# Will this change to a Trainium2 kernel pass its check?

The kernel runs 3 model parts in a row (nomic, lumina, bloom560) on the 8 cores of one Trainium2 chip. It is written with Tile and Bass and kept as a source tree under src/, which a build step joins into one file. The check builds it, runs it in the instruction-level simulator with the race detector on, and compares the outputs with a reference. The source before the change passes.

## The change

~~~diff
--- a/src/common/attention.py
+++ b/src/common/attention.py
@@ -69,11 +69,12 @@
             mark = core.on_act(out, in_, "Copy", (done,))
         slot.give(mark)
         self.rows_ready = mark
-    def run(self, between=()):
-        units = self.heads * self.per_head
+    def begin(self):
         jobs, rows = self._feed(0)
         for f, *a in jobs + [rows]:
             f(*a)
+    def run(self):
+        units = self.heads * self.per_head
         exps, n = {}, self.tiles
         later = {}
         for u in range(units):
@@ -81,24 +82,22 @@
                 step = kt + LAG if u == 0 else max(kt + LAG, RESUME + kt // 2)
                 later.setdefault(u * n + step, []).append((u, kt))
         for u in range(units):
-            if u < len(between) and between[u]:
-                between[u]()
             self.rows_ready.wait(self.core.nc.tensor)
             jobs, rows = self._feed(u + 1) if u + 1 < units else ([], None)
-            at = {min(i * (n - 3) // max(len(jobs), 1), n - 3): [] for i in range(len(jobs))}
+            at = {}
             for i, job in enumerate(jobs):
-                at[min(i * (n - 3) // len(jobs), n - 3)].append(job)
+                at.setdefault(i * (n - 3) // len(jobs), []).append(job)
             for kt in range(n):
                 self._scores(u, kt, exps)
                 for pu, pkt in later.get(u * n + kt, []):
                     self._product(pu, pkt, exps)
+                if u and kt == 1:
+                    self._invert(u - 1)
                 if u and kt == 2:
-                    self._invert(u - 1)
+                    self._scale(u - 1)
                 for f, *a in at.get(kt, []):
                     f(*a)
-                if u and kt == 3:
-                    self._scale(u - 1)
-                if rows and kt == n - 1:
+                if rows and kt == n - 2:
                     rows[0](*rows[1:])
         for step in range(units * n, units * n + n):
             for pu, pkt in later.get(step, []):
--- a/src/common/exchange.py
+++ b/src/common/exchange.py
@@ -1,8 +1,17 @@
 from concourse import bass
 from src.common.sems import Mark
-from src.common.topology import RANKS, address, engine_masks, rank_of
+from src.common.topology import RANKS, address, die, engine_masks, rank_of
+ROWS = 4
+PIECES = 255
 def _ones(masks):
     return sum(bin(m).count("1") for m in masks)
+def _start(ap):
+    return ap.start_partition() if str(ap.space).endswith("SB") or "SBUF" in str(ap.space) else 0
+def _pieces(dst, src, engine, engines, turn):
+    at = _start(dst) or _start(src)
+    runs = sorted(range(engine, src.shape[0] // ROWS, engines), key=lambda j: ((at // ROWS + j) >> 4, (at // ROWS + j) & 7))
+    first = int(len(runs) * (turn + engine // 8 / 2)) % len(runs)
+    return [([src[ROWS * j:ROWS * (j + 1)]], dst[ROWS * j:ROWS * (j + 1)]) for j in runs[first:] + runs[:first]]
 class Post:
     def __init__(self, count, left, moves, after):
         self.count, self.left, self.after = count, left, after
@@ -16,7 +25,7 @@
         self.mark = Mark(count, count.n)
         self.mark.left = Mark(left, left.n)
     def _spread(self, most):
-        self.masks = [engine_masks(r, [m[0] for m in self.moves[r]], most) for r in range(RANKS)]
+        self.masks = [engine_masks(r, [(m[0], m[2].shape[0] // ROWS) for m in self.moves[r]], most) for r in range(RANKS)]
         self.own = [_ones(masks) for masks in self.masks]
         self.came = [0] * RANKS
         for moves, masks in zip(self.moves, self.masks):
@@ -24,17 +33,28 @@
                 self.came[to] += _ones([mask])
     def _even(self):
         return len(set(self.came) - {0}) == 1 and len(set(self.own) - {0}) == 1
+    def _turn(self, r, to):
+        senders = [s for s in range(RANKS) if any(m[0] == to for m in self.moves[s])]
+        targets = sorted({m[0] for m in self.moves[r]})
+        return (senders.index(r) + targets.index(to)) % len(senders) / len(senders)
     def emit(self, pool, arm):
         r = rank_of(arm)
         for m in self.after:
             pool.wait_ge(m.count.sem, m.n)
-        transfers = []
-        for (to, dst, src), mask in zip(self.moves[r], self.masks[r]):
+        batch, n = [], 0
+        for (to, dst, src), mask in sorted(zip(self.moves[r], self.masks[r]), key=lambda m: die(m[0][0]) == die(r)):
             pa = address(arm, to)
-            transfers.append(bass.RemoteDMATransfer(
-                dma_engine_mask=mask, srcs=[src], dsts=[bass.Dst(dst, rid=pa.rid, pnc=pa.pnc, write_sem=self.count.sem)]))
-        if transfers:
-            pool.remote_dma_fused(transfers, local_sem=self.left.sem)
+            engines = [e for e in range(16) if mask >> e & 1]
+            if n + src.shape[0] // ROWS > PIECES:
+                pool.remote_dma_fused(batch, local_sem=self.left.sem)
+                batch, n = [], 0
+            for i, e in enumerate(engines):
+                pieces = [(s, [bass.Dst(d, rid=pa.rid, pnc=pa.pnc, write_sem=self.count.sem)])
+                          for s, d in _pieces(dst, src, i, len(engines), self._turn(r, to))]
+                batch.append(bass.RemoteDMATransfer(dma_engine_mask=1 << e, pieces=pieces))
+                n += len(pieces)
+        if batch:
+            pool.remote_dma_fused(batch, local_sem=self.left.sem)
         else:
             pool.sem_inc(self.left.sem, max(self.own))
         if not self.came[r]:
--- a/src/common/topology.py
+++ b/src/common/topology.py
@@ -4,13 +4,13 @@
 def die(rank):
     return rank // 4
 def engine_masks(rank, targets, most=16):
-    far = [i for i, t in enumerate(targets) if die(t) != die(rank)]
+    far = [i for i, (t, _) in enumerate(targets) if die(t) != die(rank)]
     near = [i for i in range(len(targets)) if i not in far]
     masks = [0] * len(targets)
     for who, engines in ((far, FAR), (near, NEAR if far else NEAR + FAR)):
         share = min(len(engines) // len(who), most) if who else 0
         for n, i in enumerate(who):
-            masks[i] = sum(1 << e for e in engines[n * share:(n + 1) * share])
+            masks[i] = sum(1 << e for e in engines[n * share:n * share + min(share, targets[i][1])])
             assert masks[i], (rank, targets)
     return masks
 def rank_of(arm):
--- a/src/lumina/attention.py
+++ b/src/lumina/attention.py
@@ -7,12 +7,15 @@
     for view, value in constants(t["l_KT"], t["l_QT"], t["l_V"]):
         after = [exchange.chore(lambda pool, view=view, value=value: pool.memset(view, value), after)]
     return after[0]
-def attend(core):
+def prepare(core):
     t = core.t
     att = Attention(core, t["l_att_at"], HEADS, T, UNIT, T, rows_on_dve=False)
     def dest(h, cols):
         return t["l_mixA"][64 * h:64 * (h + 1), cols] if h < 2 else t["l_mixB"][:, cols]
     att.bind(t["l_KT"], t["l_QT"], t["l_V"], dest, core.banks.wide(0, 2), core.banks.ring(4, 5, 6), core.banks.slot[7])
+    att.begin()
+    return att
+def attend(core, att):
     att.run()
     core.banks.unwide(att.wide, 0, 2)
     return att.scaled
--- a/src/nomic/attention.py
+++ b/src/nomic/attention.py
@@ -7,12 +7,15 @@
         core.pool.mark().wait(pool)
         mark = core.on_pool(pool.memset(view, value))
     return mark
-def attend(core):
+def prepare(core):
     t = core.t
     att = Attention(core, t["n_att_at"], HEADS, OWN, UNIT, T, rows_on_dve=True)
     def dest(h, cols):
         return t["n_mixA"][64 * h:64 * (h + 1), cols] if h < 2 else t["n_mixB"][:, cols]
     att.bind(t["n_KT"], t["n_QT"], t["n_V"], dest, core.banks.wide(0, 2), core.banks.ring(4, 5, 6), core.banks.slot[7])
+    att.begin()
+    return att
+def attend(core, att):
     att.run()
     core.banks.unwide(att.wide, 0, 2)
     return att.scaled
--- a/src/nomic/plan.py
+++ b/src/nomic/plan.py
@@ -21,6 +21,7 @@
     a.take("n_mixB", [64, OWN], BF16, (N_ATT, N_OUT))
     a.take("n_x1_main", [128, D], BF16, (N_OUT, N_FIN))
     a.take("n_x1_rest", [REST, D], BF16, (N_OUT, N_FIN))
+    core.t["n_att_at"] = Region(core, a.at, a.at + 7680, (N_QKV, N_ATT))
     a.take("n_x1T", [128, 4, KD, BLOCK], BF16, (N_OUT, N_FFN))
     a.take("n_rs_main", [128, 3, D], BF16, (N_FFN, N_FIN))
     a.take("n_rs_rest", [128, D], BF16, (N_FFN, N_FIN))
@@ -35,7 +36,6 @@
     k.take("n_KT", [128, HEADS, T], BF16)
     k.take("n_QT", [128, HEADS, OWN], BF16)
     k.take("n_V", [128, T // 128, HEADS, 128], BF16)
-    core.t["n_att_at"] = Region(core, F1, WO, (N_ATT, N_ATT))
     f = Region(core, F1, WO, (N_FIN, L_OUT))
     f.take("n_y_main", [128, D], BF16)
     f.take("n_y_rest", [REST, D], BF16)
--- a/src/schedule.py
+++ b/src/schedule.py
@@ -54,21 +54,22 @@
     ready = prep.tables(core)
     prep.turn_x(core, turn, range(5, 10))
     prep.turn_tables(core, turn, ready)
+    core.params.turn(core.banks.slot[5])
     l_prep.turn(core, turn, l_prep.spread(core))
     core.mark_all(pe, v)
     rope = Rope(core, core.t["n_rope_at"], UNIT, "halves", core.banks.ring(0, 1), core.banks.ring(2, 3))
     core.stream.need(pe, "w_kA", "w_qA", "w_B")
     rope.run([n_qkv.keys_a(core, c) for c in range(4)] + [n_qkv.queries_a(core, c) for c in range(2)]
              + [n_qkv.single_b(core, c) for c in range(4)])
-    core.params.turn(core.banks.slot[6])
+    core.dve.mark().wait(pe)
+    padded.wait(pe)
+    scond = l_mod.condition(core)
+    core.pin_table()
+    att = n_att.prepare(core)
     n_qkv.values(core, core.banks.ring(4, 5))
-    core.params.ready.wait(act)
-    scond = l_mod.condition(core)
-    core.mark_all(pe, v, act)
-    padded.wait(pe)
     l_in.weights(core, "l_wo", "lumina_w_o", core.now(), 4)
-    core.pin_table()
-    scaled = n_att.attend(core)
+    core.act.mark().wait(pe)
+    scaled = n_att.attend(core, att)
     arrived = n_att.send(core, exchange, scaled)
     tiles = n_out.project(core, arrived)
     l_mod.matvec(core, range(5), scond)
@@ -127,15 +128,16 @@
     xn_came.wait(pe)
     v.wait_ge(xn_came.count.sem, xn_came.n)
     rope = Rope(core, core.t["l_rope_at"], L_UNIT, "pairs", core.banks.ring(0, 1), core.banks.ring(2, 3), core.banks.ring(4, 5))
-    rope.run(l_qkv.jobs(core))
+    rope.run(l_qkv.jobs(core)).wait(pe)
+    core.l_padded.wait(pe)
+    att = l_att.prepare(core)
     l_qkv.values(core, core.banks.ring(6, 7))
-    core.mark_all(pe, v, act)
-    core.l_padded.wait(pe)
+    core.act.mark().wait(pe)
     cache = b_cache.Cache(core)
     for piece in range(2):
         cache.load(piece, core.now())
     b_cache.values(core, core.now())
-    scaled = l_att.attend(core)
+    scaled = l_att.attend(core, att)
     arrived = l_att.send(core, exchange, scaled)
     core.mark_all(pe, v, act)
     x2 = l_out.project(core, arrived)
~~~

## Review

The change splits the attention start into begin, rewrites the exchange into pieces, and moves n_att_at in nomic/plan.py. This read asks what Attention in src/common/attention.py does at start and in run.

~~~text
$ cat -n src/common/attention.py | sed -n '1,80p'
1	from concourse import mybir
2	from src.common.banks import BANK
3	from src.common.core import BF16, F32
4	from src.common.mm import accumulate
5	from src.common.sems import Ring, Slot
6	SCALE = 0.125
7	MAXROWS = slice(64, 66)
8	LAG, RESUME = 2, 5
9	def constants(KT, QT, V):
10	    return [(KT[64:128, :, :], 0.0), (QT[64:128, :, :], 0.0), (V[:, :, :, 64:128], 1.0), (KT[MAXROWS, :, :], -1.0)]
11	class Attention:
12	    def __init__(self, core, region, heads, queries, unit, keys, rows_on_dve):
13	        self.core, self.heads, self.queries, self.unit, self.keys = core, heads, queries, unit, keys
14	        self.tiles, self.per_head = keys // 128, queries // unit
15	        self.width = keys // (2 * -(-keys // (2 * BANK)))
16	        self.parts = keys // (2 * self.width)
17	        self.rows_on_dve = rows_on_dve
18	        qt = queries // 128
19	        self.part = region.take("att_part", [128, heads * qt, self.parts], F32)
20	        self.top = region.take("att_top", [128, heads * qt], F32)
21	        self.split = region.take("att_split", [128, heads * qt, 2], BF16)
22	        self.probs = Ring(Slot(region.take(f"att_p{i}", [128, unit], BF16)) for i in range(7))
23	        self.sums = Slot(region.take("att_sums", [64, unit], F32))
24	    def bind(self, KT, QT, V, dest, wide, narrow, product):
25	        self.KT, self.QT, self.V, self.dest = KT, QT, V, dest
26	        self.wide, self.narrow, self.product = wide, narrow, product
27	    def _feed(self, u):
28	        h, j = divmod(u, self.per_head)
29	        first, last = -(-j * self.unit // 128), -(-(j + 1) * self.unit // 128)
30	        jobs = [(self._job, h, q, p) for q in range(first, last) for p in range(self.parts)]
31	        return jobs, (self._rows, h, first, last)
32	    def _job(self, h, q, p):
33	        core, w, v = self.core, self.width, self.core.nc.vector
34	        slot = self.wide.next()
35	        pair = slot.take(core.nc.tensor)
36	        lhsT = self.QT[:, h, 128 * q:128 * (q + 1)]
37	        for b in range(2):
38	            at = (2 * p + b) * w
39	            inst = accumulate(core, pair[:, b, 0:w], [(lhsT, self.KT[:, h, at:at + w])])
40	        done = core.pe.by(inst)
41	        done.wait(v)
42	        col = h * (self.queries // 128) + q
43	        mark = core.dve.by(v.tensor_reduce(self.part[:, col, p:p + 1], pair[:, :, 0:w], mybir.AxisListType.XY, mybir.AluOpType.max))
44	        slot.give(mark)
45	    def _rows(self, h, first, last):
46	        core, v, pe = self.core, self.core.nc.vector, self.core.nc.tensor
47	        base = h * (self.queries // 128)
48	        cols = slice(base + first, base + last)
49	        core.dve.mark().wait(v)
50	        top = self.part[:, cols, 0]
51	        if self.parts > 1:
52	            top = self.top[:, cols]
53	            core.dve.by(v.tensor_reduce(top, self.part[:, cols, :], mybir.AxisListType.X, mybir.AluOpType.max)).wait(v)
54	        core.dve.by(v.tensor_copy(self.split[:, cols, 0], top)).wait(v)
55	        ready = core.dve.by(v.tensor_sub(self.split[:, cols, 1], top, self.split[:, cols, 0]))
56	        slot = self.wide.next()
57	        pair = slot.take(pe)
58	        ready.wait(pe)
59	        for q in range(first, last):
60	            at = 128 * (q - first)
61	            inst = core.nc.tensor.matmul(pair[0:2, 0, at:at + 128], lhsT=self.split[:, base + q, :], rhs=core.c["ident"],
62	                                         start=True, stop=True)
63	        done = core.pe.by(inst)
64	        out, in_ = self.QT[MAXROWS, h, 128 * first:128 * last], pair[0:2, 0, 0:128 * (last - first)]
65	        if self.rows_on_dve:
66	            done.wait(v)
67	            mark = core.dve.by(v.tensor_copy(out, in_))
68	        else:
69	            mark = core.on_act(out, in_, "Copy", (done,))
70	        slot.give(mark)
71	        self.rows_ready = mark
72	    def run(self, between=()):
73	        units = self.heads * self.per_head
74	        jobs, rows = self._feed(0)
75	        for f, *a in jobs + [rows]:
76	            f(*a)
77	        exps, n = {}, self.tiles
78	        later = {}
79	        for u in range(units):
80	            for kt in range(n):
~~~

This read asks how src/common/exchange.py counts engines and arrivals before the change, for the piece counts of the new code.

~~~text
$ cat -n src/common/exchange.py | sed -n '1,80p'
1	from concourse import bass
2	from src.common.sems import Mark
3	from src.common.topology import RANKS, address, engine_masks, rank_of
4	def _ones(masks):
5	    return sum(bin(m).count("1") for m in masks)
6	class Post:
7	    def __init__(self, count, left, moves, after):
8	        self.count, self.left, self.after = count, left, after
9	        self.moves = [moves(r) for r in range(RANKS)]
10	        self._spread(16)
11	        if not self._even():
12	            self._spread(min(_ones([m]) for masks in self.masks for m in masks))
13	            assert self._even(), (self.came, self.own)
14	        count.n += max(self.came)
15	        left.n += max(self.own)
16	        self.mark = Mark(count, count.n)
17	        self.mark.left = Mark(left, left.n)
18	    def _spread(self, most):
19	        self.masks = [engine_masks(r, [m[0] for m in self.moves[r]], most) for r in range(RANKS)]
20	        self.own = [_ones(masks) for masks in self.masks]
21	        self.came = [0] * RANKS
22	        for moves, masks in zip(self.moves, self.masks):
23	            for (to, _, _), mask in zip(moves, masks):
24	                self.came[to] += _ones([mask])
25	    def _even(self):
26	        return len(set(self.came) - {0}) == 1 and len(set(self.own) - {0}) == 1
27	    def emit(self, pool, arm):
28	        r = rank_of(arm)
29	        for m in self.after:
30	            pool.wait_ge(m.count.sem, m.n)
31	        transfers = []
32	        for (to, dst, src), mask in zip(self.moves[r], self.masks[r]):
33	            pa = address(arm, to)
34	            transfers.append(bass.RemoteDMATransfer(
35	                dma_engine_mask=mask, srcs=[src], dsts=[bass.Dst(dst, rid=pa.rid, pnc=pa.pnc, write_sem=self.count.sem)]))
36	        if transfers:
37	            pool.remote_dma_fused(transfers, local_sem=self.left.sem)
38	        else:
39	            pool.sem_inc(self.left.sem, max(self.own))
40	        if not self.came[r]:
41	            pool.sem_inc(self.count.sem, max(self.came))
42	class Chore:
43	    def __init__(self, count, build, after):
44	        self.count, self.build, self.after = count, build, after
45	        count.n += 1
46	        self.mark = Mark(count, count.n)
47	    def emit(self, pool, arm):
48	        for m in self.after:
49	            pool.wait_ge(m.count.sem, m.n)
50	        self.build(pool).then_inc(self.count.sem, 1)
51	class Exchange:
52	    def __init__(self, core):
53	        self.core, self.items = core, []
54	    def post(self, name, moves, after=()):
55	        p = Post(self.core.count(name), self.core.count(name + "_left"), moves, list(after))
56	        self.items.append(p)
57	        return p.mark
58	    def chore(self, build, after=()):
59	        c = Chore(self.core.pool, build, list(after))
60	        self.items.append(c)
61	        return c.mark
62	    def emit(self):
63	        pool = self.core.nc.gpsimd
64	        counts = {id(p.left): p.left for p in self.items if isinstance(p, Post)}
65	        for arm in pool.switch_core_id(n=256):
66	            for item in self.items:
67	                item.emit(pool, arm)
68	            for left in counts.values():
69	                pool.wait_ge(left.sem, left.n)
~~~

Post.emit gave one transfer per move; _rows ends with mark rows_ready, and wide slots order tensor and vector. Hazards named: partition rows lost in pieces of ROWS=4, uneven arrivals, SBUF overlap of n_att_at, lost act waits. This read asks how run orders exps, products, invert and scale.

~~~text
$ cat -n src/common/attention.py | sed -n '72,151p'
72	    def run(self, between=()):
73	        units = self.heads * self.per_head
74	        jobs, rows = self._feed(0)
75	        for f, *a in jobs + [rows]:
76	            f(*a)
77	        exps, n = {}, self.tiles
78	        later = {}
79	        for u in range(units):
80	            for kt in range(n):
81	                step = kt + LAG if u == 0 else max(kt + LAG, RESUME + kt // 2)
82	                later.setdefault(u * n + step, []).append((u, kt))
83	        for u in range(units):
84	            if u < len(between) and between[u]:
85	                between[u]()
86	            self.rows_ready.wait(self.core.nc.tensor)
87	            jobs, rows = self._feed(u + 1) if u + 1 < units else ([], None)
88	            at = {min(i * (n - 3) // max(len(jobs), 1), n - 3): [] for i in range(len(jobs))}
89	            for i, job in enumerate(jobs):
90	                at[min(i * (n - 3) // len(jobs), n - 3)].append(job)
91	            for kt in range(n):
92	                self._scores(u, kt, exps)
93	                for pu, pkt in later.get(u * n + kt, []):
94	                    self._product(pu, pkt, exps)
95	                if u and kt == 2:
96	                    self._invert(u - 1)
97	                for f, *a in at.get(kt, []):
98	                    f(*a)
99	                if u and kt == 3:
100	                    self._scale(u - 1)
101	                if rows and kt == n - 1:
102	                    rows[0](*rows[1:])
103	        for step in range(units * n, units * n + n):
104	            for pu, pkt in later.get(step, []):
105	                self._product(pu, pkt, exps)
106	        self._invert(units - 1)
107	        self._scale(units - 1)
108	        return self.core.dve.mark()
109	    def _scores(self, u, kt, exps):
110	        core = self.core
111	        h, j = divmod(u, self.per_head)
112	        slot = self.narrow.next()
113	        ps = slot.take(core.nc.tensor)[:, 0:self.unit]
114	        done = core.pe.by(accumulate(core, ps, [(self.KT[:, h, 128 * kt:128 * (kt + 1)], self.QT[:, h, self.unit * j:self.unit * (j + 1)])]))
115	        p = self.probs.next()
116	        p.take(core.nc.scalar)
117	        mark = core.on_act(p.view[:, :], ps, "Exp", (done,), scale=SCALE)
118	        slot.give(mark)
119	        exps[u, kt] = (p, mark)
120	    def _product(self, u, kt, exps):
121	        core, h = self.core, u // self.per_head
122	        p, mark = exps.pop((u, kt))
123	        if kt == 0:
124	            self.product.take(core.nc.tensor)
125	        mark.wait(core.nc.tensor)
126	        ps = self.product.view[:, 0:self.unit]
127	        inst = core.nc.tensor.matmul(ps, lhsT=self.V[:, kt, h, :], rhs=p.view[:, :], start=kt == 0, stop=kt == self.tiles - 1)
128	        done = core.pe.by(inst)
129	        p.give(done)
130	        self.multiplied = done
131	    def _invert(self, u):
132	        core, w = self.core, self.unit
133	        self.sums.take(core.nc.scalar)
134	        ln = core.on_act(self.sums.view[:, :], self.product.view[64:128, 0:w], "Ln", (self.multiplied,))
135	        self.inverse = core.on_act(self.sums.view[:, :], self.sums.view[:, :], "Exp", (ln,), scale=-1.0)
136	    def _scale(self, u):
137	        core, w, v = self.core, self.unit, self.core.nc.vector
138	        h, j = divmod(u, self.per_head)
139	        self.inverse.wait(v)
140	        mark = core.dve.by(v.tensor_mul(self.dest(h, slice(w * j, w * (j + 1))), self.product.view[0:64, 0:w], self.sums.view[:, :]))
141	        self.product.give(mark)
142	        self.sums.give(mark)
143	        self.scaled = getattr(self, "scaled", []) + [mark]
~~~

The exchange counts ones in each mask, while the pieces floor-divide rows by four. This search asks which posts exist in src/ and where their moves are defined.

~~~text
$ grep -rnE 'exchange\.post|def moves|\.post\(|engine_masks|remote_dma|_left' src
src/bloom/attention.py:91:    return exchange.post("b_mix", lambda r: [(to, t["b_mixes"][:, r, :], t["b_mix"][:, :]) for to in range(8)], [core.mix_ready])
src/bloom/qkv.py:15:    def moves(r):
src/bloom/qkv.py:17:    return exchange.post("b_x", moves, [mark])
src/bloom/out.py:14:    return exchange.post("b_y", lambda r: [(to, t["b_ys"][:, r, :], t["b_y"][:, :]) for to in range(8)], [mark])
src/bloom/out.py:51:    return exchange.post("b_parts", lambda r: [(to, t["b_parts"][B * r:B * (r + 1), :], t["b_part"][:, :]) for to in range(8)], [mark])
src/schedule.py:100:    mix_left = [m.left for m in arrived]
src/schedule.py:101:    l_in.weights(core, "l_wu", "lumina_w_up", [*core.now(), *mix_left], 4)
src/schedule.py:102:    l_in.weights(core, "l_wd", "lumina_w_down", [*core.now(), *mix_left], 4)
src/schedule.py:152:    core.h2T_left = came.left
src/schedule.py:171:    for m in (core.h2T_left, rs[2].left):
src/common/exchange.py:3:from src.common.topology import RANKS, address, engine_masks, rank_of
src/common/exchange.py:19:        self.masks = [engine_masks(r, [m[0] for m in self.moves[r]], most) for r in range(RANKS)]
src/common/exchange.py:37:            pool.remote_dma_fused(transfers, local_sem=self.left.sem)
src/common/exchange.py:55:        p = Post(self.core.count(name), self.core.count(name + "_left"), moves, list(after))
src/common/topology.py:6:def engine_masks(rank, targets, most=16):
src/nomic/finish.py:44:    def moves(r):
src/nomic/finish.py:48:    return exchange.post("n_y0", moves, marks)
src/nomic/attention.py:21:    def moves(which, blocks):
src/nomic/attention.py:34:    marks = [exchange.post("n_mix_a", moves("A", range(4)), [scaled[3]])]
src/nomic/attention.py:35:    marks += [exchange.post("n_mix_b", moves("B", range(4)), [scaled[5]])]
src/nomic/ffn.py:39:    out = [exchange.post("n_rs_rest", rests, marks[4])]
src/nomic/ffn.py:41:        out.append(exchange.post("n_rs_main", mains(s), marks[s]))
src/nomic/out_proj.py:64:    def moves(r):
src/nomic/out_proj.py:67:    return exchange.post("n_x1T", moves, marks)
src/lumina/handover.py:25:    def moves(r):
src/lumina/handover.py:27:    return exchange.post("l_xnT", moves, [ready])
src/lumina/mod.py:18:    def moves(r):
src/lumina/mod.py:20:    return exchange.post("l_mod", moves, [mark])
src/lumina/finish.py:20:    def moves(r):
src/lumina/finish.py:23:    exchange.post("l_y1", moves, [mark])
src/lumina/attention.py:21:    def moves(which):
src/lumina/attention.py:33:    return [exchange.post("l_mix_a", moves("A"), [scaled[3]]), exchange.post("l_mix_b", moves("B"), [scaled[5]])]
src/lumina/ffn.py:24:    def moves(r):
src/lumina/ffn.py:29:    return exchange.post(f"l_rs{half}{third}", moves, [m for tile in marks for m in tile])
src/lumina/out_proj.py:52:    def moves(r):
src/lumina/out_proj.py:55:    return exchange.post("l_h2T", moves, marks)
~~~

The new emit builds RemoteDMATransfer with pieces in place of srcs and dsts. This search asks where the library defines that class and its counts of semaphore increments.

~~~text
$ grep -rnE 'RemoteDMATransfer|pieces|remote_dma_fused' lib/concourse
(library or docs, not printed)
~~~

The diff moves n_att_at from Region F1 to WO into the arena that holds n_x1T. This read asks which tensors src/nomic/plan.py places at those bytes, and for which stages.

~~~text
$ cat -n src/nomic/plan.py | sed -n '1,60p'
1	from src.common.arena import Region
2	from src.common.core import BF16, F32
3	from src.common.layout import A, F1, F2, P, W, WO
4	from src.common.norms import Moments
5	from src.common.stages import L_OUT, N_ATT, N_FFN, N_FIN, N_OUT, N_PREP, N_QKV
6	from src.nomic.config import BLOCK, D, FT, HEADS, KD, OWN, REST, T, UNIT
7	def place(core):
8	    w = Region(core, W, A, (N_PREP, N_FFN))
9	    w.take("n_wqkv", [128, KD, 3 * 64 * HEADS], BF16, (N_PREP, N_QKV))
10	    w.take("n_wo", [128, KD, D], BF16, (N_PREP, N_OUT))
11	    w.take("n_wg", [128, KD, FT * 128], BF16)
12	    w.take("n_wu", [128, KD, FT * 128], BF16)
13	    w.take("n_wd", [128, FT, D], BF16)
14	    a = Region(core, A, F1, (N_PREP, N_FIN))
15	    a.take("n_rows", [128, 4, D], BF16)
16	    a.take("n_x_main", [128, D], BF16, (N_PREP, N_OUT))
17	    a.take("n_x_rest", [REST, D], BF16, (N_PREP, N_OUT))
18	    core.t["n_mo"] = [Moments(a, f"n_mo{i}", 2) for i in range(2)]
19	    a.take("n_mixT", [128, KD, BLOCK], BF16, (N_ATT, N_OUT))
20	    a.take("n_mixA", [128, OWN], BF16, (N_ATT, N_OUT))
21	    a.take("n_mixB", [64, OWN], BF16, (N_ATT, N_OUT))
22	    a.take("n_x1_main", [128, D], BF16, (N_OUT, N_FIN))
23	    a.take("n_x1_rest", [REST, D], BF16, (N_OUT, N_FIN))
24	    a.take("n_x1T", [128, 4, KD, BLOCK], BF16, (N_OUT, N_FFN))
25	    a.take("n_rs_main", [128, 3, D], BF16, (N_FFN, N_FIN))
26	    a.take("n_rs_rest", [128, D], BF16, (N_FFN, N_FIN))
27	    e = Region(core, F1, F2 + 1024, (N_PREP, N_QKV))
28	    e.take("n_xT", [128, KD, T], BF16)
29	    e.take("n_tabT", [128, 2, T], BF16)
30	    core.t["n_rope_at"] = Region(core, e.at, e.at + 4608, (N_QKV, N_QKV))
31	    e.take("n_x_nat", [128, 10, D + 256], BF16, (N_PREP, N_PREP))
32	    e.at += 1024 + 2560
33	    e.take("n_cs", [128, 2, 10, 32], BF16, (N_PREP, N_PREP))
34	    k = Region(core, F2 + 1024, P, (N_PREP, N_ATT))
35	    k.take("n_KT", [128, HEADS, T], BF16)
36	    k.take("n_QT", [128, HEADS, OWN], BF16)
37	    k.take("n_V", [128, T // 128, HEADS, 128], BF16)
38	    core.t["n_att_at"] = Region(core, F1, WO, (N_ATT, N_ATT))
39	    f = Region(core, F1, WO, (N_FIN, L_OUT))
40	    f.take("n_y_main", [128, D], BF16)
41	    f.take("n_y_rest", [REST, D], BF16)
42	    f.life = (N_OUT, N_OUT)
43	    f.take("n_xhat_main", [128, D], BF16)
44	    f.take("n_xhat_rest", [REST, D], BF16)
45	    f.take("n_x1T_own", [128, KD, BLOCK], BF16, (N_OUT, N_FFN))
46	    h = Region(core, F2, P, (N_FFN, N_FFN))
47	    h.take("n_silu", [128, 3, UNIT], BF16)
48	    m = Region(core, h.at, P, (N_FIN, N_FIN))
49	    m.take("n_mid", [128, D], F32)
50	    m.take("n_mid_rest", [REST, D], F32)
51	    h.take("n_hidT", [128, FT, OWN], BF16)
52	    h.take("n_part", [128, 5, D], BF16, (N_FFN, N_FIN))
~~~

Plan lines 18 to 28 put n_x1T after n_x1_rest, so new n_att_at of 7680 bytes shares bytes with n_x1T, which peers may fill. The exchange takes marks from scaled[3] and scaled[5] per the grep. This read asks which blocks nomic/attention.py sends and the source shapes of those moves.

~~~text
$ cat -n src/nomic/attention.py | sed -n '1,40p'
1	from src.common.attention import Attention, constants
2	from src.common.heads import head_slots
3	from src.nomic.config import BLOCK, HEADS, OWN, T, UNIT
4	def surround(core):
5	    t, pool = core.t, core.nc.gpsimd
6	    for view, value in [*constants(t["n_KT"], t["n_QT"], t["n_V"]), (t["l_ones"][:, :], 1.0)]:
7	        core.pool.mark().wait(pool)
8	        mark = core.on_pool(pool.memset(view, value))
9	    return mark
10	def attend(core):
11	    t = core.t
12	    att = Attention(core, t["n_att_at"], HEADS, OWN, UNIT, T, rows_on_dve=True)
13	    def dest(h, cols):
14	        return t["n_mixA"][64 * h:64 * (h + 1), cols] if h < 2 else t["n_mixB"][:, cols]
15	    att.bind(t["n_KT"], t["n_QT"], t["n_V"], dest, core.banks.wide(0, 2), core.banks.ring(4, 5, 6), core.banks.slot[7])
16	    att.run()
17	    core.banks.unwide(att.wide, 0, 2)
18	    return att.scaled
19	def send(core, exchange, scaled):
20	    t = core.t
21	    def moves(which, blocks):
22	        def of(r):
23	            g, h = divmod(r, 2)
24	            pair, (tile, row) = head_slots(g)
25	            out = []
26	            for i in blocks:
27	                cols = slice(BLOCK * i, BLOCK * (i + 1))
28	                if which == "A":
29	                    out.append((2 * i + h, t["n_mixT"][:, pair, :], t["n_mixA"][:, cols]))
30	                else:
31	                    out.append((2 * i + h, t["n_mixT"][row:row + 64, tile, :], t["n_mixB"][:, cols]))
32	            return out
33	        return of
34	    marks = [exchange.post("n_mix_a", moves("A", range(4)), [scaled[3]])]
35	    marks += [exchange.post("n_mix_b", moves("B", range(4)), [scaled[5]])]
36	    return marks
~~~

The posted n_x1T is at src/nomic/out_proj.py line 67. This read asks which ranks send n_x1T to which, and after which arrivals it starts.

~~~text
$ cat -n src/nomic/out_proj.py | sed -n '1,80p'
1	from src.common.banks import half_words
2	from src.common.mm import accumulate, transposes
3	from src.common.norms import rstd, stats
4	from src.nomic.config import BLOCK, D, EPS, KD, MAIN, REST
5	HALF = D // 2
6	ROWS = ((MAIN, 0, "main"), (REST, MAIN, "rest"))
7	def project(core, arrived):
8	    t, pe, c = core.t, core.nc.tensor, core.c
9	    core.stream.need(pe, "n_wo", "n_x_own")
10	    for m in arrived:
11	        m.wait(pe)
12	    out = []
13	    for n, (rows, at, name) in enumerate(ROWS):
14	        halves = []
15	        for j in range(2):
16	            cols = slice(HALF * j, HALF * (j + 1))
17	            bank = core.banks.slot[2 * n + j]
18	            ps = bank.take(pe)[0:rows, 0:HALF]
19	            accumulate(core, ps, [(c["ident"][0:rows, 0:rows], t[f"n_x_{name}"][0:rows, cols])], stop=False)
20	            accumulate(core, ps, [(t["n_mixT"][:, k, at:at + rows], t["n_wo"][:, k, cols]) for k in range(KD)], start=False)
21	            halves.append(ps)
22	        out.append((halves, core.pe.by(core.last_matmul)))
23	    return out
24	def normalize(core, tiles):
25	    t, v, pe = core.t, core.nc.vector, core.nc.tensor
26	    ready = []
27	    for (rows, at, name), (halves, done), mo in zip(ROWS, tiles, t["n_mo"]):
28	        agg = stats(core, mo, rows, halves, [done])
29	        inv = rstd(core, mo, rows, EPS, [agg])
30	        inv.wait(v)
31	        agg.wait(v)
32	        hat = t[f"n_xhat_{name}"]
33	        for j in range(2):
34	            mark = core.dve.by(v.tensor_scalar(hat[0:rows, HALF * j:HALF * (j + 1)], halves[j], mo.mean(rows), mo.inv(rows),
35	                                               core.alu.subtract, core.alu.mult))
36	        for j in range(2):
37	            core.banks.slot[(0 if name == "main" else 2) + j].give(mark)
38	        ready.append(mark)
39	    banks = core.banks.slot[4], core.banks.slot[5]
40	    ps = [half_words(b.take(pe))[:, 0:KD // 2 * BLOCK].rearrange("p (k c) -> p k c", c=BLOCK) for b in banks]
41	    for (rows, at, name), mark in zip(ROWS, ready):
42	        mark.wait(pe)
43	        turned = core.pe.by(transposes(core, [(ps[k % 2][:, k // 2, at:at + rows], t[f"n_xhat_{name}"][0:rows, 128 * k:128 * (k + 1)]) for k in range(KD)]))
44	    turned.wait(v)
45	    for k in range(KD):
46	        out, gain, bias = t["n_x1T_own"][:, k, :], core.params.col("n_g_a", k), core.params.col("n_b_a", k)
47	        if k % 2:
48	            a = core.on_act(out, ps[1][:, k // 2, :], "Identity", (turned,), scale=gain, bias=bias)
49	        else:
50	            d = core.dve.by(v.tensor_scalar(out, ps[0][:, k // 2, :], gain, bias, core.alu.mult, core.alu.add))
51	    banks[0].give(d)
52	    banks[1].give(a)
53	    return a, d
54	def natural(core):
55	    t, v = core.t, core.nc.vector
56	    core.stream.need(v, "n_rows")
57	    for rows, at, name in ROWS:
58	        hat, x1 = t[f"n_xhat_{name}"], t[f"n_x1_{name}"]
59	        core.dve.by(v.tensor_mul(x1[0:rows, :], hat[0:rows, :], t["n_rows"][0:rows, 0, :])).wait(v)
60	        mark = core.dve.by(v.tensor_add(x1[0:rows, :], x1[0:rows, :], t["n_rows"][0:rows, 1, :]))
61	    return mark
62	def send(core, exchange, marks):
63	    t = core.t
64	    def moves(r):
65	        g, h = divmod(r, 2)
66	        return [(2 * i + h, t["n_x1T"][:, (g - i) % 4, :, :], t["n_x1T_own"][:, :, :]) for i in range(4)]
67	    return exchange.post("n_x1T", moves, marks)
~~~

The x1T senders wait on n_mix from their whole group (out_proj.py 10 to 11), which follows scaled[5], so that overlap looks ordered. The diff calls rope.run(...).wait(pe) for lumina and core.dve.mark().wait(pe) for nomic. This read asks what src/common/rope.py returns and which engines write the outputs.

~~~text
$ cat -n src/common/rope.py | sed -n '1,80p'
1	from src.common.core import BF16, F32
2	from src.common.mm import accumulate
3	from src.common.sems import Ring, Slot
4	class Job:
5	    def __init__(self, pairs, cos, sin, dests, norm=None, shape=None):
6	        self.pairs, self.cos, self.sin, self.dests, self.norm = pairs, cos, sin, dests, norm
7	        self.shape = shape or (lambda view: view)
8	class Norm:
9	    def __init__(self, bias, gain, gained, eps):
10	        self.bias, self.gain, self.gained, self.eps = bias, gain, gained, eps
11	class Rope:
12	    def __init__(self, core, region, width, swap, banks_in, banks_swap, banks_norm=None):
13	        self.core, self.width, self.swap = core, width, core.c[swap]
14	        self.raw = Ring(Slot(region.take(f"rope_raw{i}", [128, width], BF16)) for i in range(3))
15	        self.part = Ring(Slot(region.take(f"rope_part{i}", [128, 2, width], BF16)) for i in range(2))
16	        self.banks_in, self.banks_swap, self.banks_norm = banks_in, banks_swap, banks_norm
17	        if banks_norm:
18	            self.square = Ring(Slot(region.take(f"rope_sq{i}", [128, width], BF16)) for i in range(2))
19	            self.inv = Ring(Slot((region.take(f"rope_ln{i}", [128, width], F32), region.take(f"rope_inv{i}", [128, width], BF16))) for i in range(2))
20	        self.pending = None
21	    def run(self, jobs):
22	        for job in jobs:
23	            self._project(job)
24	        return self.flush()
25	    def flush(self):
26	        if self.pending:
27	            self._turn(*self.pending)
28	            self.pending = None
29	        return self.core.dve.mark()
30	    def _project(self, job):
31	        core, n = self.core, self.width
32	        bank = self.banks_in.next()
33	        ps = bank.take(core.nc.tensor)[:, 0:n]
34	        done = core.pe.by(accumulate(core, job.shape(ps), job.pairs))
35	        raw = self.raw.next()
36	        raw.take(core.nc.scalar)
37	        if job.norm:
38	            copied = core.on_act(raw.view[:, :], ps, "Identity", (done,), scale=job.norm.gain, bias=job.norm.gained)
39	            sq = self.square.next()
40	            sq.take(core.nc.scalar)
41	            squared = core.on_act(sq.view[:, :], ps, "Square", bias=job.norm.bias)
42	            bank.give(squared)
43	        else:
44	            sq = squared = None
45	            copied = core.on_act(raw.view[:, :], ps, "Copy", (done,))
46	            bank.give(copied)
47	        if self.pending:
48	            self._turn(*self.pending)
49	        self.pending = (job, raw, copied, sq, squared)
50	    def _scale(self, job, sq, squared):
51	        core, n = self.core, self.width
52	        bank = self.banks_norm.next()
53	        ps = bank.take(core.nc.tensor)[:, 0:n]
54	        squared.wait(core.nc.tensor)
55	        summed = core.pe.by(accumulate(core, ps, [(core.c["heads"], sq.view[:, :])]))
56	        sq.give(summed)
57	        slot = self.inv.next()
58	        ln, inv = slot.take(core.nc.scalar)
59	        mark = core.on_act(ln[:, :], ps, "Ln", (summed,), scale=1.0 / 64, bias=core.c[f"eps{job.norm.eps}"])
60	        bank.give(mark)
61	        return slot, inv, core.on_act(inv[:, :], ln[:, :], "Exp", (mark,), scale=-0.5)
62	    def _turn(self, job, raw, copied, sq, squared):
63	        core, n, v = self.core, self.width, self.core.nc.vector
64	        bank = self.banks_swap.next()
65	        ps = bank.take(core.nc.tensor)[:, 0:n]
66	        copied.wait(core.nc.tensor)
67	        swapped = core.pe.by(accumulate(core, ps, [(self.swap, raw.view[:, :])]))
68	        if job.norm:
69	            slot, inv, inverted = self._scale(job, sq, squared)
70	        part = self.part.next()
71	        part.take(v)
72	        copied.wait(v)
73	        core.dve.by(v.tensor_mul(part.view[:, 0, :], raw.view[:, :], job.cos))
74	        swapped.wait(v)
75	        both = core.dve.by(v.tensor_mul(part.view[:, 1, :], ps, job.sin))
76	        bank.give(both)
77	        raw.give(both)
78	        both.wait(v)
79	        if job.norm:
80	            core.dve.by(v.tensor_add(part.view[:, 0, :], part.view[:, 0, :], part.view[:, 1, :])).wait(v)
~~~

Open is which engine writes rope's destinations. This read asks how _turn ends, since the wait on ACT before prepare is gone.

~~~text
$ cat -n src/common/rope.py | sed -n '78,100p'
78	        both.wait(v)
79	        if job.norm:
80	            core.dve.by(v.tensor_add(part.view[:, 0, :], part.view[:, 0, :], part.view[:, 1, :])).wait(v)
81	            inverted.wait(v)
82	        for first, rows, dest in job.dests:
83	            span = slice(first, first + rows)
84	            if job.norm:
85	                mark = core.dve.by(v.tensor_mul(dest, part.view[span, 0, :], inv[span, :]))
86	            else:
87	                mark = core.dve.by(v.tensor_add(dest, part.view[span, 0, :], part.view[span, 1, :]))
88	        part.give(mark)
89	        if job.norm:
90	            slot.give(mark)
~~~

Rope's destinations are all DVE writes (rope.py 85 to 87), so the DVE mark covers Q and K. Rows in each move decide whether the floor by ROWS=4 loses partitions. This search asks for the source and target of the remaining moves in the tree.

~~~text
$ grep -rnE 'return \[\(|return \(?\[|out\.append\(\(|take\("(b_mix|b_y|b_part|b_x|b_mixes|b_ys|b_parts|l_xnT_own)|def (rests|mains|moves)|for to in|\[\(.*\) for' src
src/bloom/plan.py:20:    c.take("b_parts", [128, D], BF16)
src/bloom/plan.py:21:    c.take("b_xT_own", [128, KD, B], BF16)
src/bloom/plan.py:25:    r.take("b_xT", [128, KD, B], BF16)
src/bloom/plan.py:26:    r.take("b_mixes", [128, KD, B], BF16)
src/bloom/plan.py:27:    r.take("b_ys", [128, KD, B], F32)
src/bloom/plan.py:28:    s.take("b_x", [128, KD, B], F32)
src/bloom/plan.py:41:    s.take("b_mix", [128, B], BF16)
src/bloom/plan.py:43:    s.take("b_y", [128, B], F32)
src/bloom/plan.py:47:    e.take("b_part", [B, D], BF16)
src/bloom/attention.py:39:    accumulate(core, ps, [(t["b_Q"][:, b, :], t["b_KT"][:, b, :]) for b in range(B)])
src/bloom/attention.py:63:    done = core.pe.by(transposes(core, [(ps[:, j, :], t["b_P"][:, 128 * j:128 * (j + 1)]) for j in range(4)]))
src/bloom/attention.py:78:                           [(t["b_V"][:, b, h, 64 * j:64 * (j + 1)], t["b_PT"][:, j, B * h + b:B * h + b + 1]) for j in range(4)])
src/bloom/attention.py:91:    return exchange.post("b_mix", lambda r: [(to, t["b_mixes"][:, r, :], t["b_mix"][:, :]) for to in range(8)], [core.mix_ready])
src/bloom/qkv.py:11:    done = core.pe.by(transposes(core, [(ps[:, k, :], t["l_y"][0:B, 128 * k:128 * (k + 1)]) for k in range(KD)]))
src/bloom/qkv.py:15:    def moves(r):
src/bloom/qkv.py:16:        return [(to, t["b_xT"][:, :, :], t["b_xT_own"][:, :, :]) for to in range(8)] if r == 0 else []
src/bloom/qkv.py:28:        accumulate(core, ps[:, n, :], [(t["b_wqkv"][:, k, 128 * n:128 * (n + 1)], t["b_h"][:, k, :]) for k in range(KD)])
src/bloom/out.py:10:    done = core.pe.by(accumulate(core, ps, [(t["b_wo"][:, k, :], t["b_mixes"][:, k, :]) for k in range(KD)]))
src/bloom/out.py:14:    return exchange.post("b_y", lambda r: [(to, t["b_ys"][:, r, :], t["b_y"][:, :]) for to in range(8)], [mark])
src/bloom/out.py:26:        accumulate(core, ps[:, m, :], [(t["b_wu"][:, k, 128 * m:128 * (m + 1)], t["b_h"][:, k, :]) for k in range(KD)])
src/bloom/out.py:47:        done = core.pe.by(accumulate(core, ps, [(t["b_hid"][:, m, :], t["b_wd"][:, m, cols]) for m in range(FT)]))
src/bloom/out.py:51:    return exchange.post("b_parts", lambda r: [(to, t["b_parts"][B * r:B * (r + 1), :], t["b_part"][:, :]) for to in range(8)], [mark])
src/common/core.py:26:        return [c.mark() for c in (self.pe, self.act, self.dve)]
src/common/attention.py:10:    return [(KT[64:128, :, :], 0.0), (QT[64:128, :, :], 0.0), (V[:, :, :, 64:128], 1.0), (KT[MAXROWS, :, :], -1.0)]
src/common/attention.py:30:        jobs = [(self._job, h, q, p) for q in range(first, last) for p in range(self.parts)]
src/common/glu.py:13:                done.append(core.pe.by(accumulate(core, shaped, [(weights(m, k), r) for k, r in enumerate(rhs)])))
src/common/glu.py:37:            done = core.pe.by(accumulate(core, ps, [(lhsT(t, k), w) for k, w in enumerate(weights(cols))]))
src/common/norms.py:21:    return [view[:, width * i:width * (i + 1)] for i in range(n)]
src/nomic/finish.py:17:                pairs = [(c["ident"], t["n_part"][:, 0, cols])] + [(c["ident"], t["n_rs_main"][:, s, cols]) for s in range(3)]
src/nomic/finish.py:23:        out.append((halves, core.pe.by(core.last_matmul)))
src/nomic/finish.py:44:    def moves(r):
src/nomic/finish.py:46:        return [(0, y0[256 + MAIN * b:256 + MAIN * (b + 1), :], t["n_y_main"][:, :]),
src/nomic/attention.py:21:    def moves(which, blocks):
src/nomic/attention.py:29:                    out.append((2 * i + h, t["n_mixT"][:, pair, :], t["n_mixA"][:, cols]))
src/nomic/attention.py:31:                    out.append((2 * i + h, t["n_mixT"][row:row + 64, tile, :], t["n_mixB"][:, cols]))
src/nomic/ffn.py:16:            out.append((cols, lambda view, a=first, n=n: view.rearrange("p (i j) -> p i j", j=BLOCK)[:, :, a:a + n]))
src/nomic/ffn.py:31:    def mains(s):
src/nomic/ffn.py:34:            return [(2 * ((g + s) % 4) + h, t["n_rs_main"][:, s - 1, :], t["n_part"][:, s, :])]
src/nomic/ffn.py:36:    def rests(r):
src/nomic/ffn.py:38:        return [(2 * ((g + s) % 4) + h, t["n_rs_rest"][32 * s:32 * s + 32, :], t["n_part"][32 * s:32 * s + 32, 4, :]) for s in range(4)]
(79 lines in all)
~~~

The transfer's piece semantics stay open, and an earlier search pointed to lib/concourse/tile.py line 1141. This read asks how Tile treats several fused sends and their local semaphore.

~~~text
$ cat -n lib/concourse/tile.py | sed -n '1138,1200p'
(library or docs, not printed)
~~~

The docstring in lib/concourse/tile.py lines 1141 to 1159 showed that each incremented write_sem gains one per engine of the mask; it did not say what local_sem gains from a call without local_sem_later. No hazard fired on the lines read. Open stay the piece limit and the row selection of l_y1. Does the changed kernel pass the check?

## Verdict

1. The change starts attention before values, moves n_att_at, advances invert, scale and rows, and cuts sends into pieces.
2. Memory: n_att_at now shares bytes with n_x1T (nomic/plan.py 22 to 24). A peer posts n_x1T after both n_mix arrivals (out_proj.py 10 and 11); n_mix_b follows scaled[5] (attention.py 35), the last scale, so scratch is finished. Stages N_QKV to N_ATT and N_OUT stay apart for the arena.
3. Q and K are DVE writes (rope.py 85 to 87), constants have the padded waits, V has the ACT mark before attend. Values use other banks than wide 0 to 3.
4. The last product of a head unit falls at kt 1 of the next, before invert there; scale at kt 2 precedes the next product.
5. Counts: one increment per engine bit, engines capped at rows // 4, batches within 255; printed row counts 128, 64, 32 divide by 4.
6. The heaviest risk is the piece form itself: local_sem gains and limits were not read, and the l_y1 rows stay open. Weighed as likely sound.

Forecast: passes.

## The check

~~~text
tile_stack_nomic_lumina_bloom560.py: 47 modules, 2029 lines
Relative error of output 0 in the simulator: 4.466e-03
Relative error of output 1 in the simulator: 5.064e-03
Relative error of output 2 in the simulator: 6.525e-03
1 passed
~~~

## What the pass rests on

The check passed with relative errors of 4.466e-03, 5.064e-03 and 6.525e-03. The placement of n_att_at in src/nomic/plan.py is the choice that carries the early begin. Does the old place at F1, where n_xT begins, fail once begin precedes values?

The new place of n_att_at, after n_x1_rest, keeps the scratch off n_xT, which starts at F1 and is likely read by n_qkv.values. Since att.begin now precedes values, scratch at F1 would be written by the DVE in _job and _rows first. The PE waits for the ready mark in _rows, so the later reads are ordered after those writes. They should find att_part bytes under n_xT, a bad read and not a race. In the plan the old n_att_at has the stage N_ATT alone, and n_xT ends at N_QKV, so their stages do not meet.

~~~diff
--- a/src/nomic/plan.py
+++ b/src/nomic/plan.py
@@ -21,7 +21,7 @@
     a.take("n_mixB", [64, OWN], BF16, (N_ATT, N_OUT))
     a.take("n_x1_main", [128, D], BF16, (N_OUT, N_FIN))
     a.take("n_x1_rest", [REST, D], BF16, (N_OUT, N_FIN))
-    core.t["n_att_at"] = Region(core, a.at, a.at + 7680, (N_QKV, N_ATT))
+    core.t["n_att_at"] = Region(core, F1, WO, (N_ATT, N_ATT))
     a.take("n_x1T", [128, 4, KD, BLOCK], BF16, (N_OUT, N_FFN))
     a.take("n_rs_main", [128, 3, D], BF16, (N_FFN, N_FIN))
     a.take("n_rs_rest", [128, D], BF16, (N_FFN, N_FIN))
~~~

Likely a bad read: the build should pass, then the simulator should report that a read of n_xT in accumulate finds memory potentially conflicting with att_part, att_top and att_split.

~~~text
tile_stack_nomic_lumina_bloom560.py: 47 modules, 2029 lines
E   concourse.bass_interp.WorkerFailure: Worker process crashed during simulation: 1 (exit code 1), 2 (exit code 1), 3 (exit code 1), 4 (exit code 1), 5 (exit code 1), 6 (exit code 1), 7 (exit code 1), 8 (exit code 1)
E   Worker 1 raised RuntimeError: Attempt to read data for sbuf tensor timed_kernel/n_xT_116 (id: 28) accessed memory that's potentially conflicting with
E     - timed_kernel/att_part_744 (debug: Some(OpDebugInfo(OpDebugInfoData { op_name: None, tensorizer_id: None, filename: Some("tile_stack_nomic_lumina_bloom560.py"), lineno: Some(64), bass_funcname: Some("common_arena__Arena.place"), kernel_name: Some("test_tile_stack_nomic_lumina_bloom560:timed_kernel"), 
E     - timed_kernel/att_top_745 (debug: Some(OpDebugInfo(OpDebugInfoData { op_name: None, tensorizer_id: None, filename: Some("tile_stack_nomic_lumina_bloom560.py"), lineno: Some(64), bass_funcname: Some("common_arena__Arena.place"), kernel_name: Some("test_tile_stack_nomic_lumina_bloom560:timed_kernel"), 
E     - timed_kernel/att_split_746 (debug: Some(OpDebugInfo(OpDebugInfoData { op_name: None, tensorizer_id: None, filename: Some("tile_stack_nomic_lumina_bloom560.py"), lineno: Some(64), bass_funcname: Some("common_arena__Arena.place"), kernel_name: Some("test_tile_stack_nomic_lumina_bloom560:timed_kernel"), 
E    [len(self.mem_ids) = 175]
E   caused by RuntimeError: in instruction I-796: OpDebugInfo(OpDebugInfoData { op_name: None, tensorizer_id: None, filename: Some("tile_stack_nomic_lumina_bloom560.py"), lineno: Some(318), bass_funcname: Some("common_mm__accumulate"), kernel_name: Some("test_tile_stack_nomic_lumina_bloom560:timed_kernel"), 
E   (The other workers' errors are in this exception's `raised`, and on stderr.)
1 failed
~~~

## Why

The changed kernel passed. In src/nomic/plan.py it moves n_att_at from F1, where n_xT begins, to the bytes behind n_x1_rest, and src/schedule.py calls n_att.prepare, hence att.begin, whose jobs write att_part, before n_qkv.values. With only the old place restored, the build went through and the run failed: a read of n_xT in accumulate met memory potentially conflicting with att_part, att_top and att_split. The message does not name the calling stage; n_qkv.values is the likely reader. The runs do not isolate the new waits, the earlier invert and scale, or the pieces in src/common/exchange.py. In these versions, nomic's attention scratch at F1 held while its attention started after n_qkv.values and failed once it started before, whereas scratch behind n_x1_rest held with the early start.

Read before the verdict: src/common/attention.py:1-80, src/common/exchange.py:1-80, src/common/attention.py:72-151, src/nomic/plan.py:1-60, src/nomic/attention.py:1-40, src/nomic/out_proj.py:1-80, src/common/rope.py:1-80, src/common/rope.py:78-100, lib/concourse/tile.py:1138-1200.
